# Will this change to a Trainium2 kernel pass its check?

The kernel runs 3 model parts in a row (gte, moonl, ernie) on the 8 cores of one Trainium2 chip. It is written with Tile and Bass and kept as a source tree under src/, which a build step joins into one file. The check builds it, runs it in the instruction-level simulator with the race detector on, and compares the outputs with a reference. The source before the change passes.

## The change

~~~diff
--- a/src/common/exchange.py
+++ b/src/common/exchange.py
@@ -2,7 +2,8 @@
 ARMS = 128
 SENT = 16
 FIRST_BITS = {1: 16, 2: 16, 3: 16, 4: 8, 5: 8, 6: 8, 7: 8}
-FIRST_GOT = sum(FIRST_BITS.values())
+FIRST_GOT_BY_DIE = [sum(n for r, n in FIRST_BITS.items() if r // 4 == d) for d in range(2)]
+FIRST_GOT = sum(FIRST_GOT_BY_DIE)
 GOT = 16
 def to_all(k, dst, src, arrived, sent, kind, pattern, **sizes):
     k.nc.gpsimd.remote_dma_broadcast_einops(dst, src, remote_sem=arrived, local_sem=sent, sizes=sizes or None, **{kind: pattern})
@@ -25,13 +26,16 @@
     first = PhysicalAddress.from_phys(logical_to_physical_core_id(arm.logical - arm.logical % 8))
     return first, get_dma_mask_from_physical(arm.pa.phys, first.phys)
 def to_first(k, slots, src, arrived):
+    pair = arrived if isinstance(arrived, tuple) else (arrived,)
+    gains = FIRST_GOT_BY_DIE if len(pair) > 1 else [FIRST_GOT]
     for arm in k.nc.gpsimd.switch_core_id(n=ARMS):
         r = arm.logical % 8
         if r:
             first, mask = route_to_first(arm)
             assert mask.bit_count() == FIRST_BITS[r], (arm.logical, mask)
-            k.nc.gpsimd.remote_dma(slots[r], src, remote_sem=arrived, local_sem=k.s.sent, pid=first.pnc, routing_id=first.rid, dma_engine_mask=mask)
-            k.nc.gpsimd.sem_inc(arrived, FIRST_GOT)
+            k.nc.gpsimd.remote_dma(slots[r], src, remote_sem=pair[r // 4 % len(pair)], local_sem=k.s.sent, pid=first.pnc, routing_id=first.rid, dma_engine_mask=mask)
+            for sem, n in zip(pair, gains):
+                k.nc.gpsimd.sem_inc(sem, n)
         if r == 0 or FIRST_BITS[r] < SENT:
             k.nc.gpsimd.sem_inc(k.s.sent, SENT - FIRST_BITS.get(r, 0))
 
--- a/src/common/fill.py
+++ b/src/common/fill.py
@@ -9,6 +9,8 @@
     def __call__(self, n):
         for _ in range(n):
             self.taken += next(self.steps, self) is not self
+    def beat(self, i, every):
+        self(i % every == every - 1)
     def to(self, n):
         self(n - self.taken)
     def rest(self):
--- a/src/common/sems.py
+++ b/src/common/sems.py
@@ -8,11 +8,11 @@
     "mtd", "op", "gt", "up", "ga", "hd", "dn", "pt", "su",
     "ro", "mt8", "mtp", "mtc", "lt", "la", "lx", "lz", "ltt", "rk", "rq", "qx", "lp", "kn", "ke", "qo_d", "qo_a", "ko", "rx", "y1", "y3",
     "fh", "fg", "fa", "fd", "fp", "fs", "mz",
-    "kp", "kev_a", "kev_d", "eq", "er", "erp", "es", "em", "emp", "ew", "ev", "en", "eo", "er2", "er3", "ex", "eg", "eh", "ed", "ef", "ey",
+    "kp", "kev_a", "kev_d", "ep", "er", "em", "ew", "en", "er3", "ex", "eh", "ed", "ef", "ey",
     "rwp", "rw", "rwa",
-    "hi", "xa", "xx1", "xp1_1", "xp1_2", "xp1_3", "l0", "xk", "xl", "xn", "xr", "xm", "xx2", "xp2_1", "xp2_2", "xp2_3", "l1", "xf1", "xp3_1", "xp3_2", "xp3_3", "xo", "xh", "x2A", "xf", "sent",
+    "hi", "xa", "xx1", "xp1_1", "xp1_2", "xp1_3", "l0", "xk", "xl", "xn", "xr", "xm", "xx2", "xp2_1", "xp2_2", "xp2_3", "l1", "l1b", "xf1", "xp3_1", "xp3_2", "xp3_3", "xo", "xh", "x2A", "xf", "sent",
     "s_mix", "s_x1", "s_part", "s_lat", "s_mmix", "s_h2", "s_mpart", "s_f1", "s_f2",
-    "done0", "done1", "done2",
+    "done0", "done1", "done1b", "done2",
 )
 def make(tc):
     s = SimpleNamespace(**{n: tc.alloc_semaphore(n) for n in NAMES})
--- a/src/ernie/attn.py
+++ b/src/ernie/attn.py
@@ -1,6 +1,6 @@
 from src.common.isa import ACT, ALU, AX, spread
 from src.common.stream import landed
-from src.ernie.config import COLS, NK, SCALE, SEQ, SPLIT
+from src.ernie.config import COLS, LESS, MAXIMA, MIXED, NEW_LESS, NK, SCALE, SCORES, SEQ, SPLIT, SUMS
 PARTS = ((6, 0, SPLIT), (7, SPLIT, NK - SPLIT))
 def bank(k, part):
     b, _, n = PARTS[part]
@@ -17,44 +17,46 @@
         pe.matmul(new[:, 8 * j : 8 * j + 8], e.eq6[:, 8, j : j + 1].to_broadcast([128, 128]), q, start=j == 0, stop=j == SEQ - 1)
     for part, (_, first, n) in enumerate(PARTS):
         for t in range(n):
+            k.fill(1)
             for j in range(SEQ):
                 last = pe.matmul(bank(k, part)[:, t, 8 * j : 8 * j + 8], e.kT[:, 11 * j + first + t, :], e.eq6[:, 0:8, j], start=t == 0 and j == 0, stop=t == n - 1 and j == SEQ - 1)
-        last.then_inc(s.es, 1)
+        last.then_inc(s.ep, 1)
     k.fill(6)
     pe.wait_ge(s.em, 4)
-    pe.transpose(k.bank.f32(4, 128, rows=(0, COLS)), e.m1[:], k.c.id_f[:]).then_inc(s.emp, 1)
+    pe.transpose(k.bank.f32(4, 128, rows=(0, COLS)), e.m1[:], k.c.id_f[:]).then_inc(s.ep, 1)
     k.fill(4)
     pe.wait_ge(s.em, 6)
     for part, (_, _, n) in enumerate(PARTS):
-        pe.matmul(bank(k, part), k.c.ones[:COLS, :], spread(e.dg[:], 1, n), start=False, stop=True, skip_group_check=True).then_inc(s.emp, 1)
-    pe.matmul(new, k.c.ones[:COLS, :], e.dg[:], start=False, stop=True, skip_group_check=True).then_inc(s.emp, 1)
+        pe.matmul(bank(k, part), k.c.ones[:COLS, :], spread(e.dg[:], 1, n), start=False, stop=True, skip_group_check=True).then_inc(s.ep, 1)
+    pe.matmul(new, k.c.ones[:COLS, :], e.dg[:], start=False, stop=True, skip_group_check=True).then_inc(s.ep, 1)
     k.fill(5)
     pe.wait_ge(s.ew, 2)
     for t in range(NK):
         last = pe.matmul(k.bank.f32(4, COLS), k.c.ones[:], e.pT[:, t, :], start=t == 0, stop=t == NK - 1)
-    last.then_inc(s.ev, 1)
+    last.then_inc(s.ep, 1)
     for j in range(SEQ):
+        k.fill(1)
         for t in range(NK):
             last = pe.matmul(k.bank.f32(6, COLS)[:, 8 * j : 8 * j + 8], e.vc[:, j, t, :], e.pT[:, t, 8 * j : 8 * j + 8], start=t == 0, stop=t == NK - 1)
-    last.then_inc(s.ev, 1)
-    k.fill(3)
+    last.then_inc(s.ep, 1)
+    k.fill.to(96)
 def act(k):
     act, e, s = k.nc.scalar, k.e, k.s
     for part, (_, first, n) in enumerate(PARTS):
-        act.wait_ge(s.emp, 2 + part)
+        act.wait_ge(s.ep, LESS[part])
         act.activation(e.pT[:, first : first + n, :], bank(k, part), ACT.Exp, scale=SCALE).then_inc(s.ew, 1)
-    act.wait_ge(s.emp, 4)
+    act.wait_ge(s.ep, NEW_LESS)
     act.activation(e.pn[:], k.bank.f32(5, COLS), ACT.Exp, scale=SCALE).then_inc(s.ew, 1)
 def dve(k):
     dve, e, s = k.nc.vector, k.e, k.s
     for part, dst in enumerate((e.m1, e.m2)):
-        dve.wait_ge(s.es, part + 1)
+        dve.wait_ge(s.ep, SCORES[part])
         dve.tensor_reduce(dst[:], bank(k, part).rearrange("p t c -> p c t"), axis=AX.X, op=ALU.max).then_inc(s.em, 1)
     dve.wait_ge(s.em, 1)
     dve.tensor_tensor(e.m1[:], e.m1[:], k.bank.f32(5, COLS), op=ALU.max).then_inc(s.em, 1)
     dve.wait_ge(s.em, 3)
     dve.tensor_tensor(e.m1[:], e.m1[:], e.m2[:], op=ALU.max).then_inc(s.em, 1)
-    dve.wait_ge(s.emp, 1)
+    dve.wait_ge(s.ep, MAXIMA)
     dve.tensor_reduce(e.m3[:], k.bank.f32(4, 128, rows=(0, COLS)), axis=AX.X, op=ALU.max).then_inc(s.em, 1)
     dve.wait_ge(s.em, 5)
     dve.tensor_scalar(e.dg[:], k.c.id[:COLS, :COLS], e.m3[:], -1.0, op0=ALU.mult, op1=ALU.mult).then_inc(s.em, 1)
@@ -63,11 +65,11 @@
     groups = lambda ap: ap.rearrange("p (j g) -> p j g", g=8)
     dve.wait_ge(s.ew, 3)
     dve.tensor_tensor(groups(e.pvn[:]), groups(e.pn[:]), spread(e.qk[:, 9, :], 2, 8), op=ALU.mult).then_inc(s.en, 1)
-    dve.wait_ge(s.ev, 1)
+    dve.wait_ge(s.ep, SUMS)
     dve.tensor_tensor(e.tot[:], k.bank.f32(4, COLS), e.pn[:], op=ALU.add).then_inc(s.en, 1)
     dve.wait_ge(s.en, 2)
     dve.reciprocal(e.tot[:], e.tot[:]).then_inc(s.en, 1)
-    dve.wait_ge(s.ev, 2)
+    dve.wait_ge(s.ep, MIXED)
     dve.tensor_tensor(e.pvn[:], k.bank.f32(6, COLS), e.pvn[:], op=ALU.add).then_inc(s.en, 1)
     dve.wait_ge(s.en, 4)
     dve.tensor_tensor(e.emix[:], e.pvn[:], e.tot[:], op=ALU.mult).then_inc(s.en, 1)
--- a/src/ernie/config.py
+++ b/src/ernie/config.py
@@ -4,4 +4,5 @@
 SPLIT = 6
 FT = 3
 SCALE = 0.088388348
+PROJ, SWAP, SCORES, MAXIMA, LESS, NEW_LESS, SUMS, MIXED, OUT, ROWS, TURNED, GATE, UP, DOWN, TOTAL = 1, 2, (3, 4), 5, (6, 7), 8, 9, 10, 11, 12, 13, 14, 15, 16, 17
 
--- a/src/ernie/mlp.py
+++ b/src/ernie/mlp.py
@@ -2,7 +2,7 @@
 from src.common.exchange import FIRST_GOT
 from src.common.isa import ACT, ALU
 from src.common.stream import landed
-from src.ernie.config import FT
+from src.ernie.config import DOWN, FT, GATE, TOTAL, UP
 def pe(k):
     pe, e, s = k.nc.tensor, k.e, k.s
     for name in ("ewg", "ewu", "ewd"):
@@ -13,25 +13,25 @@
         for f in range(FT):
             for t in range(8):
                 last = pe.matmul(out[:, f], w[:, t, f * 128 : f * 128 + 128], e.h2A[:, t, :], start=t == 0, stop=t == 7)
-        last.then_inc(s.eg, 1)
+        last.then_inc(s.ep, 1)
     pe.wait_ge(s.eh, 2)
     y = k.bank.f32(7, 192).rearrange("p (t n) -> p t n", t=8)
     for m in range(8):
         for f in range(FT):
             last = pe.matmul(y[:, m, :], e.ewd[:, f, m * 128 : m * 128 + 128], e.ehid[:, f, :], start=f == 0, stop=f == FT - 1)
-    last.then_inc(s.ed, 1)
+    last.then_inc(s.ep, 1)
 def act(k):
     act, e, s = k.nc.scalar, k.e, k.s
-    act.wait_ge(s.eg, 1)
+    act.wait_ge(s.ep, GATE)
     act.activation(e.eact[:], k.bank.f32(4, 72), ACT.Silu).then_inc(s.eh, 1)
-    act.wait_ge(s.ed, 1)
+    act.wait_ge(s.ep, DOWN)
     act.copy(e.epart[:], k.bank.f32(7, 192)).then_inc(s.ed, 1)
 def dve(k):
     dve, e, s = k.nc.vector, k.e, k.s
-    dve.wait_ge(s.eg, 2)
+    dve.wait_ge(s.ep, UP)
     dve.wait_ge(s.eh, 1)
     dve.tensor_tensor(e.ehid[:].rearrange("p f n -> p (f n)"), e.eact[:], k.bank.f32(5, 72), op=ALU.mult).then_inc(s.eh, 1)
-    dve.wait_ge(s.ed, 2)
+    dve.wait_ge(s.ed, 1)
     dve.tensor_copy(e.parts[:, 0, :], e.epart[:]).then_inc(s.ef, 1)
 def clear(k):
     k.nc.gpsimd.wait_ge(k.s.ko, 2)
@@ -42,7 +42,7 @@
     k.nc.gpsimd.wait_ge(k.s.ones, 7)
 def pool(k):
     e, s = k.e, k.s
-    k.nc.gpsimd.wait_ge(s.ed, 2)
+    k.nc.gpsimd.wait_ge(s.ed, 1)
     exchange.to_first(k, [e.parts[:, r, :] for r in range(8)], e.epart[:], s.xf)
 def finish_pe(k):
     pe, e, s = k.nc.tensor, k.e, k.s
@@ -50,8 +50,8 @@
     pe.wait_ge(s.xf, FIRST_GOT)
     for r in range(8):
         last = pe.matmul(k.bank.f32(6, 192), k.c.id[:], e.parts[:, r, :], start=r == 0, stop=r == 7)
-    last.then_inc(s.ey, 1)
-    pe.wait_ge(s.ey, 2)
+    last.then_inc(s.ep, 1)
+    pe.wait_ge(s.ey, 1)
     for half in range(2):
         for t in range(4):
             last = pe.transpose(k.bank.bf(4 + half, 512, rows=(0, 24))[:, t * 128 : t * 128 + 128], e.yT[:, 4 * half + t, :], k.c.id[:])
@@ -59,7 +59,7 @@
 def finish_dve(k):
     dve, e, s = k.nc.vector, k.e, k.s
     dve.wait_ge(s.x2A, FIRST_GOT)
-    dve.wait_ge(s.ey, 1)
+    dve.wait_ge(s.ep, TOTAL)
     out = e.yT[:].rearrange("p t (i r) -> p t r i", i=3)
     dve.tensor_tensor(out, k.bank.f32(6, 192).rearrange("p (t r i) -> p t r i", t=8, r=8), e.x2A[:].rearrange("p r (t i) -> p t r i", t=8), op=ALU.add).then_inc(s.ey, 1)
     dve.wait_ge(s.rwp, 4)
--- a/src/ernie/oproj.py
+++ b/src/ernie/oproj.py
@@ -4,6 +4,7 @@
 from src.common.isa import ACT, ALU, cast, spread
 from src.common.norms import act_rstd
 from src.common.stream import landed
+from src.ernie.config import OUT, ROWS, TURNED
 def out(k):
     return k.bank.f32(7, 48).rearrange("p (t n) -> p t n", t=8)
 def pe(k):
@@ -13,22 +14,22 @@
     for m in range(8):
         for g in range(8):
             last = pe.matmul(out(k)[:, m, :], e.ewo[:, g, m * 128 : m * 128 + 128], e.emix[:, g::8], start=g == 0, stop=g == 7)
-    last.then_inc(s.eo, 1)
-    k.fill(18)
+    last.then_inc(s.ep, 1)
+    k.fill(48)
     pe.wait_ge(s.nq, 6)
     for t in range(8):
         last = pe.matmul(k.bank.f32(5, 3), k.c.ones[:], e.esq2[:, t, :], start=t == 0, stop=t == 7)
     last.then_inc(s.ns, 1)
-    k.fill(6)
+    k.fill(24)
     pe.wait_ge(s.no, 7)
     for t in range(8):
         last = pe.transpose(k.bank.bf(4, 1024, rows=(0, 3))[:, t * 128 : t * 128 + 128], e.eh2[:, t, :], k.c.id[:])
-    last.then_inc(s.er2, 1)
-    k.fill.to(192)
+    last.then_inc(s.ep, 1)
+    k.fill.rest()
     pe.wait_ge(s.xh, GOT)
     for t in range(8):
         last = pe.transpose(k.bank.bf(6, 192)[:, 24 * t : 24 * t + 24], e.h2R[:, t * 128 : t * 128 + 128], k.c.id[:24, :24])
-    last.then_inc(s.er2, 1)
+    last.then_inc(s.ep, 1)
 def act(k):
     act, e, s = k.nc.scalar, k.e, k.s
     act.wait_ge(s.ex, 3)
@@ -37,7 +38,7 @@
     act_rstd(k, k.bank.f32(5, 3), 1024, k.c.eps[:, 1:2], 5, e.ers2[:])
 def dve(k):
     dve, e, s = k.nc.vector, k.e, k.s
-    dve.wait_ge(s.eo, 1)
+    dve.wait_ge(s.ep, OUT)
     dve.tensor_copy(e.xoS[:], out(k)[:, :, 3:6]).then_inc(s.ex, 1)
     dve.tensor_tensor(e.ex2[:], out(k)[:, :, 0:3], e.x6[:, 0], op=ALU.add).then_inc(s.ex, 1)
     dve.wait_ge(s.ex, 2)
@@ -51,11 +52,11 @@
     dve.tensor_tensor(e.eh2[:], e.exg2[:], spread(e.ers2[:], 1, 8), op=ALU.mult).then_inc(s.no, 1)
 def dve_rows(k):
     dve, e, s = k.nc.vector, k.e, k.s
-    dve.wait_ge(s.er2, 1)
+    dve.wait_ge(s.ep, ROWS)
     dve.tensor_copy(e.hrow[:], k.bank.bf(4, 1024, rows=(0, 3))).then_inc(s.er3, 1)
 def dve_all(k):
     dve, e, s = k.nc.vector, k.e, k.s
-    dve.wait_ge(s.er2, 2)
+    dve.wait_ge(s.ep, TURNED)
     dve.tensor_copy(e.h2A[:].rearrange("p t n -> p (t n)"), k.bank.bf(6, 192)).then_inc(s.er3, 1)
 def pool(k):
     pool, e, s = k.nc.gpsimd, k.e, k.s
--- a/src/ernie/qkv.py
+++ b/src/ernie/qkv.py
@@ -2,6 +2,7 @@
 from src.common.isa import ACT, ALU, cast, spread
 from src.common.norms import act_rstd
 from src.common.stream import landed
+from src.ernie.config import PROJ, SWAP
 def act(k):
     act, e, s = k.nc.scalar, k.e, k.s
     act.wait_ge(s.y3, 1)
@@ -23,10 +24,11 @@
         w, first = ((e.ewq, 128 * j), (e.ewk, 0), (e.ewv, 0))[max(0, j - 7)]
         for t in range(8):
             last = pe.matmul(ps[:, j], w[:, t, first : first + 128], e.eh6[:, :, t, :], start=t == 0, stop=t == 7)
-    last.then_inc(s.eq, 1)
+            k.fill.beat(t, 5)
+    last.then_inc(s.ep, 1)
     k.fill(3)
     pe.wait_ge(s.er, 1)
-    pe.matmul(k.bank.f32(5, 54), k.c.swap_f[:], e.qk[:, 0:9].rearrange("p j n -> p (j n)"), start=True, stop=True).then_inc(s.erp, 1)
+    pe.matmul(k.bank.f32(5, 54), k.c.swap_f[:], e.qk[:, 0:9].rearrange("p j n -> p (j n)"), start=True, stop=True).then_inc(s.ep, 1)
     k.fill(2)
 def dve(k):
     dve, e, s = k.nc.vector, k.e, k.s
@@ -35,11 +37,13 @@
     dve.wait_ge(s.ng, 5)
     dve.wait_ge(s.nr, 5)
     dve.tensor_tensor(e.eh6[:], e.exg[:], spread(e.ers[:].rearrange("p (s n) -> p s n", s=2), 2, 8), op=ALU.mult).then_inc(s.no, 1)
-    dve.wait_ge(s.eq, 1)
+def dve_turn(k):
+    dve, e, s = k.nc.vector, k.e, k.s
+    dve.wait_ge(s.ep, PROJ)
     dve.tensor_copy(e.qk[:].rearrange("p j n -> p (j n)"), k.bank.f32(4, 60)).then_inc(s.er, 1)
     dve.wait_ge(s.er, 1)
     dve.tensor_scalar(e.et[:], e.qk[:, 0:9], k.c.ecs[:, 0:1], None, op0=ALU.mult).then_inc(s.er, 1)
     dve.wait_ge(s.er, 2)
-    dve.wait_ge(s.erp, 1)
+    dve.wait_ge(s.ep, SWAP)
     dve.scalar_tensor_tensor(e.eq6[:].rearrange("p j n -> p (j n)"), k.bank.f32(5, 54), k.c.ecs[:, 1:2], e.et[:].rearrange("p j n -> p (j n)"), op0=ALU.mult, op1=ALU.add).then_inc(s.er, 1)
 
--- a/src/moonl/first.py
+++ b/src/moonl/first.py
@@ -45,6 +45,7 @@
     for f in range(len(HIDDEN)):
         for i in range(8):
             last = pe.matmul(out[:, i], m.mwd[:, f, i * 128 : i * 128 + 128], m.fhid[:, f, :], start=f == 0 and i == 0, stop=f == len(HIDDEN) - 1 and i == 7)
+        k.fill(1)
     last.then_inc(s.fd, 1)
     k.fill(24)
 def act(k):
--- a/src/moonl/plan.py
+++ b/src/moonl/plan.py
@@ -1,6 +1,6 @@
 from src.common.arena import ACTS, ACTS_END, END, KB, LAND, LAND_END, W1, W2, W3, stack
 from src.common.isa import BF, F32, P
-KEEP = stack(LAND + 16 * KB, LAND_END, ("land1", (64, 8, 1024), BF), ("latA", (P, 8, 2, 64), BF), ("krA", (96, 8, 64), BF), ("qA", (96, 8, 128), BF))
+KEEP = stack(LAND + 16 * KB, LAND_END, ("land1", (64, 4, 1024), BF), ("land1b", (64, 4, 1024), BF), ("latA", (P, 8, 2, 64), BF), ("krA", (96, 8, 64), BF), ("qA", (96, 8, 128), BF))
 MLP = {**stack(W1, W2, ("mwd", (P, 6, 1024), BF)), **stack(W2, W3, ("mwg", (P, 8, 704), BF), ("mwu", (P, 8, 704), BF))}
 OUT = stack(W3 + 34 * KB, END, ("mwo", (P, 8, 1024), BF))
 IN = stack(W3, W3 + 34 * KB, ("wq9", (P, 9, 12, 128), BF), ("wkv", (P, 8, 288), BF), ("lift", (P, 2, 2, 128), BF), ("tab", (64, 2, 16), BF), ("tab8", (64, 2, 8, 16), BF))
--- a/src/moonl/rows.py
+++ b/src/moonl/rows.py
@@ -1,4 +1,7 @@
 from src.common import exchange
+from src.common.exchange import FIRST_GOT_BY_DIE
+def landing(k, r):
+    return (k.m.land1, k.m.land1b)[r // 4][:, r % 4, :]
 def half(k, x):
     return k.bank.bf(2 + x, 512, rows=(0, 64))
 def pe(k):
@@ -19,9 +22,15 @@
     dve, m, s = k.nc.vector, k.m, k.s
     dve.wait_ge(s.rw, 3)
     dve.wait_ge(s.rwa, 1)
-    dve.tensor_copy(m.land1[:, 0, :], m.mrows[:]).then_inc(s.rw, 1)
+    dve.tensor_copy(landing(k, 0), m.mrows[:]).then_inc(s.rw, 1)
 def pool(k):
     k.nc.gpsimd.wait_ge(k.s.rw, 3)
     k.nc.gpsimd.wait_ge(k.s.rwa, 1)
-    exchange.to_first(k, [k.m.land1[:, r, :] for r in range(8)], k.m.mrows[:], k.s.l1)
+    exchange.to_first(k, [landing(k, r) for r in range(8)], k.m.mrows[:], (k.s.l1, k.s.l1b))
+def pool_done(k):
+    pool, s = k.nc.gpsimd, k.s
+    pool.wait_ge(s.rw, 4)
+    for arrived, n, done in ((s.l1, FIRST_GOT_BY_DIE[0], s.done1), (s.l1b, FIRST_GOT_BY_DIE[1], s.done1b)):
+        pool.wait_ge(arrived, n)
+        pool.sem_inc(done, 1)
 
--- a/src/schedule.py
+++ b/src/schedule.py
@@ -38,9 +38,8 @@
     items += [gate(s.s_lat, 4 * SENT), gate(s.mz, 1)] + m_loads.down_w(k) + e_loads.key_value_w(k)
     items += [gate(s.kev_a, 8), gate(s.kev_d, 9)] + e_loads.queries(k)
     items += [gate(s.s_mmix, SENT)] + values
-    out = e_loads.out_w(k)
-    items += [gate(s.s_f1, 3 * SENT), gate(s.s_h2, 3 * SENT)] + out[:2]
-    items += [gate(s.s_f2, 4 * SENT)] + out[2:] + e_loads.gate_w(k) + e_loads.down_w(k) + e_loads.up_w(k)
+    items += [gate(s.s_f2, 4 * SENT)] + e_loads.out_w(k)
+    items += e_loads.gate_w(k) + e_loads.up_w(k) + e_loads.down_w(k)
     return items
 def sp(k):
     nc, s = k.nc, k.s
@@ -78,13 +77,10 @@
     m_oproj.pool(k)
     m_first.pool(k)
     e_oproj.pool(k)
-    m_mlp.pool(k, (0, 1))
+    m_mlp.pool(k, (0, 1, 2))
     e_mlp.pool(k)
-    m_mlp.pool(k, (2,))
     m_rows.pool(k)
-    nc.gpsimd.wait_ge(s.rw, 4)
-    nc.gpsimd.wait_ge(s.l1, FIRST_GOT)
-    nc.gpsimd.sem_inc(s.done1, 1)
+    m_rows.pool_done(k)
     for sem, sends in ((s.s_mpart, 3), (s.s_f1, 3), (s.s_f2, 4), (s.sent, 7)):
         nc.gpsimd.wait_ge(sem, sends * SENT)
 def pe(k):
@@ -117,7 +113,6 @@
     e_attn.pe(k)
     e_oproj.pe(k)
     e_mlp.pe(k)
-    k.fill.rest()
     m_rows.pe(k)
     e_mlp.finish_pe(k)
 def act(k):
@@ -139,12 +134,10 @@
     e_qkv.act(k)
     m_mlp.act_up(k, (0,))
     e_attn.act(k)
-    m_mlp.act_up(k, (1,))
+    m_mlp.act_up(k, (1, 2))
     e_oproj.act(k)
-    m_mlp.act_up(k, (2,), back=False)
-    m_mlp.act_parts(k, (0, 1))
+    m_mlp.act_parts(k, (0, 1, 2))
     e_mlp.act(k)
-    m_mlp.act_parts(k, (2,))
     m_rows.act(k)
     e_mlp.finish_act(k)
 def dve(k):
@@ -164,13 +157,13 @@
     m_oproj.dve(k)
     m_first.dve(k)
     e_qkv.dve(k)
+    m_mlp.dve_up(k, (0,))
+    e_qkv.dve_turn(k)
     e_attn.dve(k)
-    m_mlp.dve_up(k, (0,))
     e_attn.dve_mix(k)
+    m_mlp.dve_up(k, (1, 2))
     e_oproj.dve(k)
-    m_mlp.dve_up(k, (1,))
     e_oproj.dve_rows(k)
-    m_mlp.dve_up(k, (2,))
     e_oproj.dve_all(k)
     e_mlp.dve(k)
     m_mlp.dve_sum(k, (0, 1, 2))
@@ -185,15 +178,18 @@
     s = k.s
     k.ga, k.ma = g_attn.describe(k), m_attn.describe(k)
     placed = [t[:] for part in (k.c, k.g, k.m, k.e) for t in vars(part).values()] + [k.bank.all[:]]
-    rows = {s.done0: k.g.land0[:], s.done1: k.m.land1[:]}
+    rows = {s.done0: k.g.land0[:], s.done1: k.m.land1[:], s.done1b: k.m.land1b[:]}
     done = {(sem, 1): [t] for sem, t in rows.items()} | {(s.done2, 2): [t for t in placed if all(t.tensor.name != r.tensor.name for r in rows.values())]}
     with tc.tile_critical(name="layers", done=done):
         for program in (sp, pool, pe, act, dve):
             program(k)
     out = outs[0][:, :].rearrange("(j r) d -> j r d", r=8)
+    out1 = outs[1][:, :].rearrange("(i r) d -> i r d", r=8)
     with tc.If(k.pid == 0):
-        nc.sync.dma_start(out[16:80], k.g.land0[0:64])
-        nc.sync.dma_start(out[0:16], k.g.land0[64:80])
-        nc.sync.dma_start(outs[1][:, :].rearrange("(i r) d -> i r d", r=8), k.m.land1[:])
+        for r in range(8):
+            nc.sync.dma_start(out[16:80, r], k.g.land0[0:64, r])
+            nc.sync.dma_start(out[0:16, r], k.g.land0[64:80, r])
+        for r in range(8):
+            nc.sync.dma_start(out1[:, r], m_rows.landing(k, r))
     nc.scalar.dma_start(outs[2][:, :], k.e.erows[:])
 
~~~

## Review

The diff reorders the engine programs in src/schedule.py, merges many semaphores into s.ep and splits land1 and its counter l1. This read of src/schedule.py, the file with the most moved calls, asks in which order POOL runs the layer functions and where m_mlp.pool, e_mlp.pool and m_rows.pool stand.

~~~text
$ cat -n src/schedule.py | sed -n '18,97p'
18	from src.gte import rows as g_rows
19	from src.gte import turn as g_turn
20	from src.moonl import attn as m_attn
21	from src.moonl import first as m_first
22	from src.moonl import inp as m_inp
23	from src.moonl import lift as m_lift
24	from src.moonl import loads as m_loads
25	from src.moonl import mlp as m_mlp
26	from src.moonl import oproj as m_oproj
27	from src.moonl import plan as m_plan
28	from src.moonl import proj as m_proj
29	from src.moonl import reorder as m_reorder
30	from src.moonl import rows as m_rows
31	def loads(k):
32	    s, gate = k.s, stream.gate
33	    values = e_loads.values(k)
34	    items = g_loads.own(k) + g_loads.up_w(k) + g_loads.down_w(k) + m_loads.queries(k)
35	    items += [gate(s.s_mix, 2 * SENT)] + m_loads.latent(k)
36	    items += [gate(s.s_x1, 3 * SENT)] + m_loads.out_w(k) + m_loads.gate_up_w(k)
37	    items += [gate(s.s_part, 3 * SENT), gate(s.dn, 4)] + e_loads.keys(k)
38	    items += [gate(s.s_lat, 4 * SENT), gate(s.mz, 1)] + m_loads.down_w(k) + e_loads.key_value_w(k)
39	    items += [gate(s.kev_a, 8), gate(s.kev_d, 9)] + e_loads.queries(k)
40	    items += [gate(s.s_mmix, SENT)] + values
41	    out = e_loads.out_w(k)
42	    items += [gate(s.s_f1, 3 * SENT), gate(s.s_h2, 3 * SENT)] + out[:2]
43	    items += [gate(s.s_f2, 4 * SENT)] + out[2:] + e_loads.gate_w(k) + e_loads.down_w(k) + e_loads.up_w(k)
44	    return items
45	def sp(k):
46	    nc, s = k.nc, k.s
47	    first = g_loads.inputs(k) + g_loads.out_w(k) + g_loads.gate_w(k)
48	    stream.issue(k, first, window=sems.RING)
49	    k.pid = nc.sync.partition_id()
50	    rest = loads(k)
51	    k.at = stream.places(first + rest)
52	    stream.issue(k, rest, len(first))
53	    nc.sync.wait_ge(s.rw, 2)
54	    nc.sync.wait_ge(s.l0, FIRST_GOT)
55	    nc.sync.nop().then_inc(s.done0, 1)
56	def pool(k):
57	    nc, s = k.nc, k.s
58	    consts.pool(k)
59	    g_qkv.pool_fill(k)
60	    g_qkv.pool(k, k.g.wkh, k.g.wk, "wk")
61	    g_turn.pool(k)
62	    g_qkv.pool(k, k.g.wqh, k.g.wq, "wq")
63	    exchange.hello(k)
64	    consts.pool_loads(k)
65	    attention.pool(k, k.ga)
66	    g_attn.pool(k)
67	    g_oproj.pool(k)
68	    m_reorder.pool(k)
69	    m_first.pool_clear(k)
70	    g_mlp.pool(k)
71	    m_inp.pool(k)
72	    m_proj.pool(k)
73	    m_lift.pool(k)
74	    g_rows.pool(k)
75	    attention.pool(k, k.ma)
76	    e_mlp.clear(k)
77	    m_attn.pool(k)
78	    m_oproj.pool(k)
79	    m_first.pool(k)
80	    e_oproj.pool(k)
81	    m_mlp.pool(k, (0, 1))
82	    e_mlp.pool(k)
83	    m_mlp.pool(k, (2,))
84	    m_rows.pool(k)
85	    nc.gpsimd.wait_ge(s.rw, 4)
86	    nc.gpsimd.wait_ge(s.l1, FIRST_GOT)
87	    nc.gpsimd.sem_inc(s.done1, 1)
88	    for sem, sends in ((s.s_mpart, 3), (s.s_f1, 3), (s.s_f2, 4), (s.sent, 7)):
89	        nc.gpsimd.wait_ge(sem, sends * SENT)
90	def pe(k):
91	    k.pid_pe = k.nc.tensor.partition_id()
92	    k.nc.tensor.wait_ge(k.s.ones, 1)
93	    warm.keep(k, 6, 7)
94	    g_turn.pe(k, (0, 1, 2))
95	    g_turn.pe_biases(k)
96	    g_qkv.pe(k, 0)
97	    g_turn.pe(k, (3, 4))
~~~

The lines gave POOL's order: m_first.pool 79, e_oproj.pool 80, m_mlp.pool(0,1) 81, e_mlp.pool 82, m_mlp.pool(2,) 83, then m_rows.pool 84; the old out_w gates at 42-43 are s_f1, s_h2 and s_f2. This read of the next 80 lines of schedule.py, still following the diff's hunks, asks what order PE, ACT and DVE follow around the moved m_mlp and e_ calls.

~~~text
$ cat -n src/schedule.py | sed -n '98,177p'
98	    g_turn.pe_tables(k)
99	    g_qkv.pe(k, 1)
100	    g_qkv.pe(k, 2)
101	    g_qkv.pe_values(k)
102	    g_attn.pe(k, k.ga)
103	    g_turn.pe_own(k)
104	    params.pe(k)
105	    g_oproj.pe(k)
106	    g_mlp.pe(k)
107	    m_inp.pe(k)
108	    m_proj.pe(k)
109	    g_rows.pe(k)
110	    e_keys.pe(k)
111	    m_lift.pe(k)
112	    m_attn.pe(k, k.ma)
113	    m_oproj.pe(k)
114	    k.fill.give(m_mlp.steps(k))
115	    m_first.pe(k)
116	    e_qkv.pe(k)
117	    e_attn.pe(k)
118	    e_oproj.pe(k)
119	    e_mlp.pe(k)
120	    k.fill.rest()
121	    m_rows.pe(k)
122	    e_mlp.finish_pe(k)
123	def act(k):
124	    consts.act_loads(k)
125	    k.nc.scalar.preload_act_table_set("natural_log_exp_and_others")
126	    g_turn.act(k)
127	    g_qkv.act(k)
128	    attention.act(k, k.ga)
129	    g_turn.act_own(k)
130	    g_oproj.act(k)
131	    g_mlp.act(k)
132	    m_inp.act(k)
133	    m_proj.act(k)
134	    e_keys.act(k)
135	    m_lift.act(k)
136	    attention.act(k, k.ma)
137	    m_oproj.act(k)
138	    m_first.act(k)
139	    e_qkv.act(k)
140	    m_mlp.act_up(k, (0,))
141	    e_attn.act(k)
142	    m_mlp.act_up(k, (1,))
143	    e_oproj.act(k)
144	    m_mlp.act_up(k, (2,), back=False)
145	    m_mlp.act_parts(k, (0, 1))
146	    e_mlp.act(k)
147	    m_mlp.act_parts(k, (2,))
148	    m_rows.act(k)
149	    e_mlp.finish_act(k)
150	def dve(k):
151	    k.pid_dve = k.nc.vector.partition_id()
152	    g_turn.dve(k)
153	    g_qkv.dve(k)
154	    attention.dve(k, k.ga)
155	    params.dve(k)
156	    g_oproj.dve(k)
157	    g_mlp.dve(k)
158	    m_inp.dve(k)
159	    m_proj.dve(k)
160	    g_rows.dve(k)
161	    e_keys.dve(k)
162	    m_lift.dve(k)
163	    attention.dve(k, k.ma)
164	    m_oproj.dve(k)
165	    m_first.dve(k)
166	    e_qkv.dve(k)
167	    e_attn.dve(k)
168	    m_mlp.dve_up(k, (0,))
169	    e_attn.dve_mix(k)
170	    e_oproj.dve(k)
171	    m_mlp.dve_up(k, (1,))
172	    e_oproj.dve_rows(k)
173	    m_mlp.dve_up(k, (2,))
174	    e_oproj.dve_all(k)
175	    e_mlp.dve(k)
176	    m_mlp.dve_sum(k, (0, 1, 2))
177	    m_mlp.dve_last(k)
~~~

The diff gates out_w on s_f2 alone and drops s_f1 and s_h2, and splits l1 and merges counts into ep; this grep asks which lines of src name s_f1, s_f2, s_h2, xo, xh, xf, x2A, xf1, l1, rw, ex and ed.

~~~text
$ grep -rnE '\bs\.(s_f1|s_f2|s_h2|xo|xh|xf|x2A|xf1|l1|rw|ex|ed)\b' src
src/gte/rows.py:11:    dve.tensor_copy(g.rows[:], k.bank.bf(7, 768, rows=(0, 80))).then_inc(s.rw, 1)
src/gte/rows.py:12:    dve.wait_ge(s.rw, 1)
src/gte/rows.py:13:    dve.tensor_copy(g.land0[:, 0, :], g.rows[:]).then_inc(s.rw, 1)
src/gte/rows.py:15:    k.nc.gpsimd.wait_ge(k.s.rw, 1)
src/ernie/mlp.py:22:    last.then_inc(s.ed, 1)
src/ernie/mlp.py:27:    act.wait_ge(s.ed, 1)
src/ernie/mlp.py:28:    act.copy(e.epart[:], k.bank.f32(7, 192)).then_inc(s.ed, 1)
src/ernie/mlp.py:34:    dve.wait_ge(s.ed, 2)
src/ernie/mlp.py:45:    k.nc.gpsimd.wait_ge(s.ed, 2)
src/ernie/mlp.py:46:    exchange.to_first(k, [e.parts[:, r, :] for r in range(8)], e.epart[:], s.xf)
src/ernie/mlp.py:50:    pe.wait_ge(s.xf, FIRST_GOT)
src/ernie/mlp.py:61:    dve.wait_ge(s.x2A, FIRST_GOT)
src/ernie/oproj.py:28:    pe.wait_ge(s.xh, GOT)
src/ernie/oproj.py:34:    act.wait_ge(s.ex, 3)
src/ernie/oproj.py:41:    dve.tensor_copy(e.xoS[:], out(k)[:, :, 3:6]).then_inc(s.ex, 1)
src/ernie/oproj.py:42:    dve.tensor_tensor(e.ex2[:], out(k)[:, :, 0:3], e.x6[:, 0], op=ALU.add).then_inc(s.ex, 1)
src/ernie/oproj.py:43:    dve.wait_ge(s.ex, 2)
src/ernie/oproj.py:44:    dve.wait_ge(s.xo, GOT)
src/ernie/oproj.py:45:    dve.tensor_tensor(e.ex2[:], e.ex2[:], e.xoR[:], op=ALU.add).then_inc(s.ex, 1)
src/ernie/oproj.py:46:    dve.wait_ge(s.ex, 3)
src/ernie/oproj.py:63:    pool.wait_ge(s.ex, 1)
src/ernie/oproj.py:64:    exchange.to_partner(k, e.xoR[:], e.xoS[:], s.xo, s.sent)
src/ernie/oproj.py:66:    exchange.to_all(k, e.h2R[:], e.hrow[:], s.xh, s.sent, "repeat", "R i n -> S (R i) n")
src/ernie/oproj.py:67:    exchange.to_first(k, [e.x2A[:, r, :] for r in range(8)], flat(e.ex2), s.x2A)
src/ernie/keys.py:10:    pe.wait_ge(s.rw, 1)
src/moonl/first.py:27:    exchange.to_die(k, [(x, m.hF[:, SLOT.index(x)], m.hF[:, OWN], s.xf1) for x in range(1, 4)], s.s_f1)
src/moonl/first.py:36:    pe.wait_ge(s.xf1, 3 * GOT)
src/moonl/first.py:77:                        (3, m.frecv[:, 2, 0], m.fpart[:, three], s.xp3_3), (3, m.frecv[:, 2, 1], m.fpart[:, two], s.xp3_3)], s.s_f2)
src/moonl/rows.py:17:    k.nc.vector.tensor_copy(k.m.mrows[:, 0:512], half(k, 0)).then_inc(k.s.rw, 1)
src/moonl/rows.py:20:    dve.wait_ge(s.rw, 3)
src/moonl/rows.py:22:    dve.tensor_copy(m.land1[:, 0, :], m.mrows[:]).then_inc(s.rw, 1)
src/moonl/rows.py:24:    k.nc.gpsimd.wait_ge(k.s.rw, 3)
src/moonl/rows.py:26:    exchange.to_first(k, [k.m.land1[:, r, :] for r in range(8)], k.m.mrows[:], k.s.l1)
src/moonl/oproj.py:51:    exchange.to_die(k, [(x, k.m.h2[:, x], k.m.h2[:, 0], k.s.xx2) for x in range(1, 4)], k.s.s_h2)
src/schedule.py:42:    items += [gate(s.s_f1, 3 * SENT), gate(s.s_h2, 3 * SENT)] + out[:2]
src/schedule.py:43:    items += [gate(s.s_f2, 4 * SENT)] + out[2:] + e_loads.gate_w(k) + e_loads.down_w(k) + e_loads.up_w(k)
src/schedule.py:53:    nc.sync.wait_ge(s.rw, 2)
src/schedule.py:85:    nc.gpsimd.wait_ge(s.rw, 4)
src/schedule.py:86:    nc.gpsimd.wait_ge(s.l1, FIRST_GOT)
src/schedule.py:88:    for sem, sends in ((s.s_mpart, 3), (s.s_f1, 3), (s.s_f2, 4), (s.sent, 7)):
~~~

Order is shown at lines 110-177; s_f2 comes from src/moonl/first.py:77, s_h2 from src/moonl/oproj.py:51, s_f1 from src/moonl/first.py:27. From the dropped gate and swapped loads in the diff, this grep asks where each tile of ernie and moonl is placed and what shares its bytes, including ewo, h2, hF, fpart and land1.

~~~text
$ grep -rnE 'stack\(|\("(ewo|h2|hF|fpart|land1|ewg|ewu|ewd|mrows)"|^(W1|W2|W3|LAND|ACTS|END|KB|ACTS_END|LAND_END)|LAND_END|ACTS_END' src
src/gte/plan.py:1:from src.common.arena import ACTS, ACTS_END, KB, LAND, W0, W1, W2, W3, stack
src/gte/plan.py:3:KEEP = stack(LAND, LAND + 16 * KB, ("land0", (80, 8, 768), BF), ("recv", (40, 8, 192), BF))
src/gte/plan.py:4:MLP = stack(W0, W1, ("wg", (P, 6, 768), BF), ("wu", (P, 6, 768), BF), ("wd", (P, 6, 768), BF))
src/gte/plan.py:5:WO = stack(W1, W2, ("woA", (P, 4, 768), BF), ("woB", (P, 2, 768), BF))
src/gte/plan.py:6:IN = stack(
src/gte/plan.py:11:ATT = stack(
src/gte/plan.py:12:    ACTS, ACTS_END,
src/gte/plan.py:16:OWN = stack(ACTS_END - 3 * KB, ACTS_END, ("xo", (80, 768), BF), ("xoT", (P, 6, 80), BF))
src/gte/plan.py:17:ACT = stack(
src/gte/plan.py:18:    ACTS + 1920, ACTS_END - 3 * KB,
src/ernie/mlp.py:8:    for name in ("ewg", "ewu", "ewd"):
src/ernie/plan.py:1:from src.common.arena import ACTS_END, END, KB, W0, W1, W2, W3, stack
src/ernie/plan.py:5:KEEP = {**stack(LATER, LATER + 2 * KB, ("h2R", (24, 1024), BF)), **stack(LATER + 2 * KB, LATER + 5 * KB, ("parts", (P, 8, 192), BF)), **stack(LATER + 5 * KB, LATER + 6 * KB, ("x2A", (P, 8, 24), F32))}
src/ernie/plan.py:6:KEYS = stack(W0, W1, ("kc", (P, 6, 11, 128), BF))
src/ernie/plan.py:7:QUERIES = stack(W0, W0 + 22 * KB, ("ewq", (P, 8, 1024), BF), ("ewu", (P, 8, 384), BF))
src/ernie/plan.py:8:GATE = stack(W0 + 22 * KB, W1, ("ewg", (P, 8, 384), BF))
src/ernie/plan.py:9:CACHE = stack(W3, W3 + 34 * KB, ("kT", (P, 66, 128), BF), ("vc", (P, 6, 11, 128), BF))
src/ernie/plan.py:10:SMALL = stack(W2 + 22 * KB, W3, ("ewk", (P, 8, 128), BF), ("ewv", (P, 8, 128), BF), ("ewd", (P, 3, 1024), BF), ("hrow", (3, 1024), BF))
src/ernie/plan.py:11:OUT = stack(W3 + 34 * KB, END, ("ewo", (P, 8, 1024), BF))
src/ernie/plan.py:12:PARTNER = stack(moonl.BASE, moonl.ACT["x2"][0], ("x6", (P, 2, 8, 3), BF), ("xoR", (P, 8, 3), F32))
src/ernie/plan.py:13:ACTS = stack(
src/ernie/plan.py:14:    moonl.FIRST_END, ACTS_END,
src/ernie/plan.py:20:ROWS = stack(moonl.ACT["mhid"][0], moonl.ACT["mpart"][0], ("erows", (24, 1024), BF))
src/ernie/loads.py:15:    return pieces("ewd", k.e.ewd[:], by_row(k, "ernie_w_down"), 3)
src/ernie/loads.py:19:    return pieces("ewo", k.e.ewo[:], by_row(k, "ernie_w_o"), 2)
src/ernie/loads.py:21:    return pieces("ewg", k.e.ewg[:], by_row(k, "ernie_w_gate"), 4)
src/ernie/loads.py:23:    return pieces("ewu", k.e.ewu[:], by_row(k, "ernie_w_up"), 4)
src/moonl/plan.py:1:from src.common.arena import ACTS, ACTS_END, END, KB, LAND, LAND_END, W1, W2, W3, stack
src/moonl/plan.py:3:KEEP = stack(LAND + 16 * KB, LAND_END, ("land1", (64, 8, 1024), BF), ("latA", (P, 8, 2, 64), BF), ("krA", (96, 8, 64), BF), ("qA", (96, 8, 128), BF))
src/moonl/plan.py:4:MLP = {**stack(W1, W2, ("mwd", (P, 6, 1024), BF)), **stack(W2, W3, ("mwg", (P, 8, 704), BF), ("mwu", (P, 8, 704), BF))}
src/moonl/plan.py:5:OUT = stack(W3 + 34 * KB, END, ("mwo", (P, 8, 1024), BF))
src/moonl/plan.py:6:IN = stack(W3, W3 + 34 * KB, ("wq9", (P, 9, 12, 128), BF), ("wkv", (P, 8, 288), BF), ("lift", (P, 2, 2, 128), BF), ("tab", (64, 2, 16), BF), ("tab8", (64, 2, 8, 16), BF))
src/moonl/plan.py:8:ATT = stack(
src/moonl/plan.py:9:    BASE, ACTS_END,
src/moonl/plan.py:15:ACT = stack(
src/moonl/plan.py:16:    BASE, ACTS_END,
src/moonl/plan.py:17:    ("mixR", (64, 8, 128), BF), ("x2", (P, 8, 64), F32), ("xg2", (P, 8, 64), F32), ("rs2", (P, 64), F32), ("h2", (P, 4, 8, 64), BF),
src/moonl/plan.py:20:LATE = {**stack(ACT["xg2"][0], ACT["rs2"][0], ("mu", (P, 512), F32)), **stack(ACT["mact"][0], ACT["mhid"][0], ("mrows", (64, 1024), BF)),
src/moonl/plan.py:21:        **stack(ACT["mpart"][0], ACT["mrecv"][0], ("sq2", (P, 8, 64), BF)), **stack(ACT["mrecv"][0], ACT["y1T"][0], ("mixT", (P, 8, 64), BF))}
src/moonl/plan.py:22:FIRST = stack(ATT["mix"][0] + KB, ACTS_END, ("hF", (P, 4, 36), F32), ("frecv", (P, 3, 2, 24), BF), ("fact", (P, 72), F32), ("fhid", (P, 6, 12), BF), ("fpart", (P, 4, 24), BF), ("fu", (P, 2, 24), F32))
(45 lines in all)
~~~

The schedule names s_f2 as the gate that the diff keeps. This read of src/moonl/first.py, named by the grep at lines 27, 36 and 77, asks what that engine program has waited for before s_f2 can reach 4 sends, and where the fills in pe stand.

~~~text
$ cat -n src/moonl/first.py | sed -n '1,80p'
1	from src.common import exchange
2	from src.common.exchange import GOT
3	from src.common.isa import ALU, BF, spread
4	from src.common.norms import TABLES
5	from src.common.stream import landed
6	from src.moonl.config import CFG, FIRST, HIDDEN
7	SLOT = (1, 0, 2, 3)
8	OWN = SLOT.index(0)
9	N = 8 * FIRST
10	COLS = len(SLOT) * FIRST
11	def normed(k):
12	    return k.m.hF[:, :, 0 : N // 2].bitcast(BF).rearrange("p b (t n) -> p b t n", t=8)
13	def residual(k):
14	    return k.m.hF[:, :, N // 2 : N // 2 + N]
15	def down(k):
16	    return k.bank.f32(6, 8 * COLS).rearrange("p (m b n) -> p b m n", m=8, b=len(SLOT))
17	def columns(ap):
18	    return ap.rearrange("p (t n) -> p t n", t=8)
19	def dve_copy(k):
20	    k.nc.vector.tensor_copy(columns(residual(k)[:, OWN]), k.m.x2[:, :, 0:FIRST]).then_inc(k.s.fh, 1)
21	def dve_norm(k):
22	    m, s = k.m, k.s
23	    k.nc.vector.tensor_tensor(normed(k)[:, OWN], m.xg2[:, :, 0:FIRST], spread(m.rs2[:, 0:FIRST], 1, 8), op=ALU.mult).then_inc(s.fh, 1)
24	def pool_send(k):
25	    m, s = k.m, k.s
26	    k.nc.gpsimd.wait_ge(s.fh, 2)
27	    exchange.to_die(k, [(x, m.hF[:, SLOT.index(x)], m.hF[:, OWN], s.xf1) for x in range(1, 4)], s.s_f1)
28	def pool_clear(k):
29	    k.nc.gpsimd.wait_ge(k.s.op, 1)
30	    k.nc.gpsimd.memset(k.m.mwd[:, 5], 0.0).then_inc(k.s.mz, 1)
31	def pe(k):
32	    pe, m, s = k.nc.tensor, k.m, k.s
33	    for name in ("mwg", "mwu", "mwd"):
34	        landed(k, pe, name)
35	    pe.wait_ge(s.fh, 2)
36	    pe.wait_ge(s.xf1, 3 * GOT)
37	    for w, b in ((m.mwg, 4), (m.mwu, 5)):
38	        out = k.bank.f32(b, len(HIDDEN) * COLS).rearrange("p (f b n) -> p f b n", f=len(HIDDEN), b=len(SLOT))
39	        for f, first in enumerate(HIDDEN):
40	            for t in range(8):
41	                last = pe.matmul(out[:, f], w[:, t, first : first + 128], normed(k)[:, :, t, :], start=t == 0, stop=t == 7)
42	        last.then_inc(s.fg, 1)
43	    pe.wait_ge(s.fa, 2)
44	    out = k.bank.f32(6, 8 * COLS).rearrange("p (m c) -> p m c", m=8)
45	    for f in range(len(HIDDEN)):
46	        for i in range(8):
47	            last = pe.matmul(out[:, i], m.mwd[:, f, i * 128 : i * 128 + 128], m.fhid[:, f, :], start=f == 0 and i == 0, stop=f == len(HIDDEN) - 1 and i == 7)
48	    last.then_inc(s.fd, 1)
49	    k.fill(24)
50	def act(k):
51	    act, m, s = k.nc.scalar, k.m, k.s
52	    act.preload_act_table(CFG.FUNC)
53	    act.wait_ge(s.fg, 1)
54	    act.activation(m.fact[:], k.bank.f32(4, len(HIDDEN) * COLS), CFG.FUNC).then_inc(s.fa, 1)
55	    act.preload_act_table_set(TABLES)
56	def dve(k):
57	    dve, m, s = k.nc.vector, k.m, k.s
58	    dve.wait_ge(s.fg, 2)
59	    dve.wait_ge(s.fa, 1)
60	    dve.tensor_tensor(m.fhid[:].rearrange("p f c -> p (f c)"), m.fact[:], k.bank.f32(5, len(HIDDEN) * COLS), op=ALU.mult).then_inc(s.fa, 1)
61	    dve.wait_ge(s.fd, 1)
62	    dve.tensor_copy(m.fpart[:].rearrange("p b (m n) -> p b m n", m=8), down(k)).then_inc(s.fp, 1)
63	    for j, x in enumerate((0, 1)):
64	        b = SLOT.index(x)
65	        dve.tensor_tensor(columns(m.fu[:, j]), columns(residual(k)[:, b]), down(k)[:, b], op=ALU.add).then_inc(s.fs, 1)
66	    flat = lambda ap: ap.rearrange("p j n -> p (j n)")
67	    for x in range(1, 4):
68	        dve.wait_ge(s.fs, x + 1)
69	        dve.wait_ge((s.xp3_1, s.xp3_2, s.xp3_3)[x - 1], 2 * GOT if x == 3 else GOT)
70	        out = k.e.x6[:].rearrange("p j t n -> p (j t n)") if x == 3 else flat(m.fu[:])
71	        dve.tensor_tensor(out, flat(m.fu[:]), flat(m.frecv[:, x - 1]), op=ALU.add).then_inc(s.y3 if x == 3 else s.fs, 1)
72	def pool(k):
73	    m, s = k.m, k.s
74	    k.nc.gpsimd.wait_ge(s.fp, 1)
75	    two, three = SLOT.index(2), SLOT.index(3)
76	    exchange.to_die(k, [(1, m.frecv[:, 0], m.fpart[:, 0:2], s.xp3_1), (2, m.frecv[:, 1], m.fpart[:, two : three + 1], s.xp3_2),
77	                        (3, m.frecv[:, 2, 0], m.fpart[:, three], s.xp3_3), (3, m.frecv[:, 2, 1], m.fpart[:, two], s.xp3_3)], s.s_f2)
~~~

The stacks show mwo and ewo both at W3 + 34 KB; s_f2 follows first.py 48, 61-62, 74-77, after the mwo reader's place on PE. Those lines do not show h2's waits or the fill's content. Schedule line 114 hands m_mlp.steps to k.fill: what do the steps wait for?

~~~text
$ cat -n src/moonl/mlp.py | sed -n '1,80p'
1	from src.common import exchange, mlp, norms
2	from src.common.exchange import GOT
3	from src.common.isa import ALU
4	from src.moonl.config import CFG
5	G0, D0, P0 = 6, 4, 3
6	def steps(k):
7	    pe, m, s = k.nc.tensor, k.m, k.s
8	    pe.wait_ge(s.no, 5)
9	    pe.wait_ge(s.xx2, 3 * GOT)
10	    for g in range(len(CFG.GROUPS)):
11	        yield from mlp.up_steps(k, CFG, m.h2[:], m.mwg, m.mwu, g, G0)
12	    yield from mlp.down_steps(k, CFG, m.mhid, m.mwd, G0)
13	def act_up(k, groups, back=True):
14	    k.nc.scalar.preload_act_table(CFG.FUNC)
15	    for g in groups:
16	        mlp.up_act(k, CFG, k.m.mact, g, G0)
17	    if back:
18	        k.nc.scalar.preload_act_table_set(norms.TABLES)
19	def act_parts(k, runs):
20	    for j in runs:
21	        mlp.part_act(k, CFG, k.m.mpart, j, D0)
22	def dve_up(k, groups):
23	    for g in groups:
24	        mlp.up_dve(k, CFG, k.m.mact, k.m.mhid, g, G0)
25	def dve_sum(k, runs):
26	    m, s = k.m, k.s
27	    mlp.sum_dve(k, CFG, m.x2[:].rearrange("p t n -> p (t n)"), m.mrecv, m.mu[:], (s.xp2_1, s.xp2_2, s.xp2_3), 3, runs)
28	def dve_last(k):
29	    dve, m, s = k.nc.vector, k.m, k.s
30	    dve.wait_ge(s.su, 6)
31	    dve.wait_ge(s.dn, D0 + 4)
32	    dve.tensor_tensor(m.y1T[:].rearrange("p t n -> p (t n)"), mlp.out(k, CFG, 0), m.mu[:], op=ALU.add).then_inc(s.y1, 1)
33	def pool(k, runs):
34	    m, s = k.m, k.s
35	    for j in runs:
36	        x = CFG.ORDER[j]
37	        k.nc.gpsimd.wait_ge(s.pt, P0 + j + 1)
38	        exchange.to_die(k, [(x, m.mrecv[:, x - 1], m.mpart[:, x - 1], (s.xp2_1, s.xp2_2, s.xp2_3)[x - 1])], s.s_mpart)
~~~

The steps wait for no 5 and xx2 3*GOT and come from common mlp.up_steps and mlp.down_steps, both called with the offset G0; the step count and banks are not in these lines. This read of src/common/mlp.py, imported at line 1 there, asks which banks and waits the up, down, act and dve parts have.

~~~text
$ cat -n src/common/mlp.py | sed -n '1,80p'
1	from src.common.isa import ALU
2	SLOTS = 4
3	def bank(k, cfg, b, j):
4	    n = SLOTS * cfg.TOK
5	    return k.bank.f32(b, n, at=j * n)
6	def whole(k, cfg, b, g):
7	    return k.bank.f32(b, len(cfg.GROUPS[g]) * SLOTS * cfg.TOK)
8	def out(k, cfg, slot):
9	    return k.bank.f32(cfg.DOWN + slot, cfg.KT * cfg.TOK)
10	def up_steps(k, cfg, xp, wg, wu, g, g0):
11	    pe, s = k.nc.tensor, k.s
12	    if g >= 2:
13	        pe.wait_ge(s.hd, g0 + g - 1)
14	    for w, b, sem in ((wg, g % 2, s.gt), (wu, 2 + g % 2, s.up)):
15	        for j, f in enumerate(cfg.GROUPS[g]):
16	            first = cfg.TILES[f]
17	            dst = bank(k, cfg, b, j).rearrange("p (s n) -> p s n", s=SLOTS)
18	            for t in range(cfg.KT):
19	                last = pe.matmul(dst, w[:, t, first : first + 128], xp[:, :, t, :], start=t == 0, stop=t == cfg.KT - 1)
20	                if t == cfg.KT - 1 and f == cfg.GROUPS[g][-1]:
21	                    last.then_inc(sem, 1)
22	                yield
23	def up_act(k, cfg, buf, g, g0):
24	    act, s = k.nc.scalar, k.s
25	    src = whole(k, cfg, g % 2, g)
26	    act.wait_ge(s.gt, g0 + g + 1)
27	    if g >= 2:
28	        act.wait_ge(s.hd, g0 + g - 1)
29	    act.activation(buf[:, g % 2, : src.shape[1]], src, cfg.FUNC).then_inc(s.ga, 1)
30	def up_dve(k, cfg, buf, hid, g, g0):
31	    dve, s = k.nc.vector, k.s
32	    src, tiles = whole(k, cfg, 2 + g % 2, g), cfg.GROUPS[g]
33	    dve.wait_ge(s.up, g0 + g + 1)
34	    dve.wait_ge(s.ga, g0 + g + 1)
35	    dst = hid[:, tiles[0] : tiles[-1] + 1, :].rearrange("p m n -> p (m n)")
36	    dve.tensor_tensor(dst, buf[:, g % 2, : src.shape[1]], src, op=ALU.mult).then_inc(s.hd, 1)
37	def down_steps(k, cfg, hid, wd, g0):
38	    pe, s = k.nc.tensor, k.s
39	    for slot in cfg.ORDER:
40	        ps = out(k, cfg, slot)
41	        for g, tiles in enumerate(cfg.GROUPS):
42	            if slot == cfg.ORDER[0]:
43	                pe.wait_ge(s.hd, g0 + (max(g + 1, len(cfg.GROUPS) - 1) if cfg.DOWN < 4 else g + 1))
44	            for f in tiles:
45	                for m in range(cfg.KT):
46	                    last = pe.matmul(ps[:, m * cfg.TOK : (m + 1) * cfg.TOK], wd[:, f, m * 128 : (m + 1) * 128], hid[:, f, slot * cfg.TOK : (slot + 1) * cfg.TOK],
47	                                     start=f == 0 and m == 0, stop=f == len(cfg.TILES) - 1 and m == cfg.KT - 1)
48	                    if f == len(cfg.TILES) - 1 and m == cfg.KT - 1:
49	                        last.then_inc(s.dn, 1)
50	                    yield
51	def part_act(k, cfg, part, j, d0):
52	    act, s = k.nc.scalar, k.s
53	    x = cfg.ORDER[j]
54	    act.wait_ge(s.dn, d0 + j + 1)
55	    act.copy(part[:, x - 1], out(k, cfg, x)).then_inc(s.pt, 1)
56	def sum_dve(k, cfg, x, recv, u, arrived, u0, runs=range(SLOTS - 1)):
57	    dve, s = k.nc.vector, k.s
58	    for j in runs:
59	        slot = cfg.ORDER[j]
60	        dve.wait_ge(arrived[slot - 1], 16)
61	        if j:
62	            dve.wait_ge(s.su, u0 + j)
63	        dve.tensor_tensor(u, u if j else x, recv[:, slot - 1], op=ALU.add).then_inc(s.su, 1)
~~~

Up steps use banks 0-3 and down steps wait hd, with dve_up(1,2) placed before e_oproj.dve, so the order looks serviceable. The diff renames counters to ep and moves ey by one: which src lines still use the old names?

~~~text
$ grep -rnE '^ *(LATER|FIRST_END|BASE|W0,|W0|LAND|KB|ACTS|END)\b.*=|\bs\.(eq|erp|es|emp|ev|eo|er2|eg|ey)\b|LATE\b|DOWN *=|DOWN=|GROUPS *=|ORDER *=|HIDDEN *=|GROUPS=|mlp\.clear|RING *=' src
src/gte/config.py:5:HIDDEN = [128 * f for f in range(6)]
src/gte/config.py:6:GROUPS = [(f,) for f in range(6)]
src/gte/config.py:10:CFG = SimpleNamespace(KT=KT, TOK=TOK, TILES=HIDDEN, GROUPS=GROUPS, FUNC=FUNC, DOWN=4, ORDER=(1, 2, 3, 0))
src/gte/loads.py:3:ORDER = (1, 2, 3, 4, 0)
src/ernie/mlp.py:16:        last.then_inc(s.eg, 1)
src/ernie/mlp.py:25:    act.wait_ge(s.eg, 1)
src/ernie/mlp.py:31:    dve.wait_ge(s.eg, 2)
src/ernie/mlp.py:53:    last.then_inc(s.ey, 1)
src/ernie/mlp.py:54:    pe.wait_ge(s.ey, 2)
src/ernie/mlp.py:62:    dve.wait_ge(s.ey, 1)
src/ernie/mlp.py:64:    dve.tensor_tensor(out, k.bank.f32(6, 192).rearrange("p (t r i) -> p t r i", t=8, r=8), e.x2A[:].rearrange("p r (t i) -> p t r i", t=8), op=ALU.add).then_inc(s.ey, 1)
src/ernie/attn.py:22:        last.then_inc(s.es, 1)
src/ernie/attn.py:25:    pe.transpose(k.bank.f32(4, 128, rows=(0, COLS)), e.m1[:], k.c.id_f[:]).then_inc(s.emp, 1)
src/ernie/attn.py:29:        pe.matmul(bank(k, part), k.c.ones[:COLS, :], spread(e.dg[:], 1, n), start=False, stop=True, skip_group_check=True).then_inc(s.emp, 1)
src/ernie/attn.py:30:    pe.matmul(new, k.c.ones[:COLS, :], e.dg[:], start=False, stop=True, skip_group_check=True).then_inc(s.emp, 1)
src/ernie/attn.py:35:    last.then_inc(s.ev, 1)
src/ernie/attn.py:39:    last.then_inc(s.ev, 1)
src/ernie/attn.py:44:        act.wait_ge(s.emp, 2 + part)
src/ernie/attn.py:46:    act.wait_ge(s.emp, 4)
src/ernie/attn.py:51:        dve.wait_ge(s.es, part + 1)
src/ernie/attn.py:57:    dve.wait_ge(s.emp, 1)
src/ernie/attn.py:66:    dve.wait_ge(s.ev, 1)
src/ernie/attn.py:70:    dve.wait_ge(s.ev, 2)
src/ernie/plan.py:4:LATER = moonl.KEEP["latA"][0]
src/ernie/plan.py:13:ACTS = stack(
src/ernie/qkv.py:26:    last.then_inc(s.eq, 1)
src/ernie/qkv.py:29:    pe.matmul(k.bank.f32(5, 54), k.c.swap_f[:], e.qk[:, 0:9].rearrange("p j n -> p (j n)"), start=True, stop=True).then_inc(s.erp, 1)
src/ernie/qkv.py:38:    dve.wait_ge(s.eq, 1)
src/ernie/qkv.py:43:    dve.wait_ge(s.erp, 1)
src/ernie/oproj.py:16:    last.then_inc(s.eo, 1)
src/ernie/oproj.py:26:    last.then_inc(s.er2, 1)
src/ernie/oproj.py:31:    last.then_inc(s.er2, 1)
src/ernie/oproj.py:40:    dve.wait_ge(s.eo, 1)
src/ernie/oproj.py:54:    dve.wait_ge(s.er2, 1)
src/ernie/oproj.py:58:    dve.wait_ge(s.er2, 2)
src/ernie/keys.py:2:GROUPS = [list(range(g, min(g + 4, 66))) for g in range(0, 66, 4)]
src/moonl/config.py:4:HIDDEN = [128 * f for f in range(5)] + [576]
src/moonl/config.py:5:GROUPS = [(0, 1), (2, 3), (4, 5)]
src/moonl/config.py:10:CFG = SimpleNamespace(KT=KT, TOK=TOK, TILES=HIDDEN, GROUPS=GROUPS, FUNC=FUNC, DOWN=0, ORDER=(1, 3, 2, 0))
src/moonl/plan.py:7:BASE = ACTS + 1920 + 960 + 1536
(49 lines in all)
~~~

Every line shown lies inside ernie if it uses a counter that the diff merges into ep, and the diff rewrites it; ey stays, and mlp.py:64 still adds to it; groups are 3 pairs of 6 tiles with ORDER (1, 3, 2, 0), DOWN 0. PE must not reach the first down step, which waits hd, before DVE's dve_mix inputs exist. Which fill lines stand before MIXED, and which lines use er?

~~~text
$ grep -rnE '\bfill\b|Fill|taken|self\.steps|\bs\.er\b' src
src/gte/mlp.py:1:from src.common import exchange, fill, mlp, norms, warm
src/gte/mlp.py:18:        fill.run(mlp.up_steps(k, CFG, g.x1T[:], g.wg, g.wu, j, 0))
src/gte/mlp.py:19:    fill.run(mlp.down_steps(k, CFG, g.hid, g.wd, 0))
src/ernie/attn.py:11:    pe.wait_ge(s.er, 3)
src/ernie/attn.py:23:    k.fill(6)
src/ernie/attn.py:26:    k.fill(4)
src/ernie/attn.py:31:    k.fill(5)
src/ernie/attn.py:40:    k.fill(3)
src/ernie/qkv.py:17:    k.fill(6)
src/ernie/qkv.py:27:    k.fill(3)
src/ernie/qkv.py:28:    pe.wait_ge(s.er, 1)
src/ernie/qkv.py:30:    k.fill(2)
src/ernie/qkv.py:39:    dve.tensor_copy(e.qk[:].rearrange("p j n -> p (j n)"), k.bank.f32(4, 60)).then_inc(s.er, 1)
src/ernie/qkv.py:40:    dve.wait_ge(s.er, 1)
src/ernie/qkv.py:41:    dve.tensor_scalar(e.et[:], e.qk[:, 0:9], k.c.ecs[:, 0:1], None, op0=ALU.mult).then_inc(s.er, 1)
src/ernie/qkv.py:42:    dve.wait_ge(s.er, 2)
src/ernie/qkv.py:44:    dve.scalar_tensor_tensor(e.eq6[:].rearrange("p j n -> p (j n)"), k.bank.f32(5, 54), k.c.ecs[:, 1:2], e.et[:].rearrange("p j n -> p (j n)"), op0=ALU.mult, op1=ALU.add).then_inc(s.er, 1)
src/ernie/oproj.py:17:    k.fill(18)
src/ernie/oproj.py:22:    k.fill(6)
src/ernie/oproj.py:27:    k.fill.to(192)
src/moonl/first.py:49:    k.fill(24)
src/schedule.py:3:from src.common import exchange, fill, warm
src/schedule.py:114:    k.fill.give(m_mlp.steps(k))
src/schedule.py:120:    k.fill.rest()
src/schedule.py:183:    k = SimpleNamespace(tc=tc, nc=nc, ins=ins, outs=outs, s=sems.make(tc), bank=arena.Banks(nc), tables=consts.tables(nc), fill=fill.Fill())
src/common/fill.py:4:class Fill:
src/common/fill.py:8:        self.steps, self.taken = steps, 0
src/common/fill.py:11:            self.taken += next(self.steps, self) is not self
src/common/fill.py:13:        self(n - self.taken)
src/common/fill.py:15:        run(self.steps)
~~~

Fills before MIXED come to 24+6 (first.py), 6+10+3+2 (qkv), 11+6+4+5+6 (attn), 83 in all, below the 96 up steps, and er is waited by DVE and PE. The send counter s_h2 keeps no waiter in the diff; this read of src/moonl/oproj.py, found at line 51, asks what guards that send and h2.

~~~text
$ cat -n src/moonl/oproj.py | sed -n '1,56p'
1	from src.common import exchange, warm
2	from src.common.consts import col
3	from src.common.exchange import GOT
4	from src.common.isa import ALU, cast
5	from src.common.norms import rms_act, rms_dve, rms_pe
6	from src.common.stream import landed
7	from src.moonl import first
8	from src.moonl.inp import x
9	def out(k):
10	    return k.bank.f32(0, 512).rearrange("p (t n) -> p t n", t=8)
11	def pe(k):
12	    pe, m, s = k.nc.tensor, k.m, k.s
13	    landed(k, pe, "mwo")
14	    pe.wait_ge(s.dg, 16)
15	    pe.wait_ge(s.nm, 5)
16	    warm.keep(k, 6, 5)
17	    pe.wait_ge(s.xm, GOT)
18	    for r in range(8):
19	        last = pe.transpose(k.bank.bf(6, 512)[:, 64 * r : 64 * r + 64], m.mixR[:, r, :], k.c.id[:64, :64])
20	    last.then_inc(s.mtd, 1)
21	    warm.keep(k, 2, 5)
22	    pe.wait_ge(s.mtd, 4)
23	    for j in range(8):
24	        for r in range(8):
25	            last = pe.matmul(out(k)[:, j, :], m.mwo[:, r, j * 128 : j * 128 + 128], m.mixT[:, r, :], start=r == 0, stop=r == 7)
26	    last.then_inc(s.op, 1)
27	    warm.keep(k, 4, 5)
28	    rms_pe(k, 2, 1, m.sq2[:], k.bank.f32(1, 64), range(8))
29	    warm.keep(k, 7, 5)
30	def act(k):
31	    m = k.m
32	    k.nc.scalar.wait_ge(k.s.mtd, 3)
33	    k.nc.scalar.copy(m.mixT[:].rearrange("p r n -> p (r n)"), k.bank.bf(6, 512)).then_inc(k.s.mtd, 1)
34	    k.nc.scalar.wait_ge(k.s.rx, 2)
35	    rms_act(k, 2, 1, m.x2[:], m.sq2[:], m.rs2[:], k.bank.f32(1, 64), 8, k.c.eps[:, 1:2])
36	def dve(k):
37	    dve, m, s = k.nc.vector, k.m, k.s
38	    dve.wait_ge(s.op, 2)
39	    for a, b in ((0, 5), (6, 7)):
40	        dve.tensor_tensor(m.x2[:, a : b + 1], out(k)[:, a : b + 1], x(k, a, b), op=ALU.add).then_inc(s.rx, 1)
41	    dve.wait_ge(s.rx, 2)
42	    dve.tensor_tensor(m.xg2[:], m.x2[:], cast(col(k, "moonl_g_m"), 64), op=ALU.mult).then_inc(s.ng, 1)
43	    first.dve_copy(k)
44	    dve.wait_ge(s.ng, 4)
45	    dve.wait_ge(s.nr, 4)
46	    first.dve_norm(k)
47	    rms_dve(k, 2, 1, m.xg2[:], m.rs2[:], m.h2[:, 0])
48	def pool(k):
49	    first.pool_send(k)
50	    k.nc.gpsimd.wait_ge(k.s.no, 5)
51	    exchange.to_die(k, [(x, k.m.h2[:, x], k.m.h2[:, 0], k.s.xx2) for x in range(1, 4)], k.s.s_h2)
~~~

POOL sends h2 after no 5 with s_h2 as the send counter; those lines contain no wait on s_h2, and the diff removes the gate that waited on it, the lone wait in the src grep. Following that dropped gate, do the docs say what becomes of a sender's counter nobody waits for when the critical section or kernel ends?

~~~text
$ grep -rnE 'local_sem|in.flight|outstanding|(end|exit)s? of (the |a )?(kernel|program|critical)|kernel (end|exit)|not waited|nobody waits|never waited|unwaited|(sem|semaphore)s? (is |are |be )?(clear|reset|reus|free|releas)|(clear|reset|reus|free|releas)\w* (the |its |all |every )?sem' docs
(library or docs, not printed)
~~~

The grep pointed to docs/trainium-docs/programming-models/02-tile.md: 161 is about counters listed in done, 171 names, among the cases for which Tile has no rule, a REBASE that comes while a GpSimd DMA is unfinished, 319 says that neither a Sync dependency nor tc.strict_bb_all_engine_barrier() waits until a send with local_sem= has ended. Reading around 161-172: must the section itself wait for each send, as the lost s_h2 gate did?

~~~text
$ cat -n docs/trainium-docs/programming-models/02-tile.md | sed -n '146,178p'
(library or docs, not printed)
~~~

The page says the body must itself wait for a DMA whose counter is not listed in done; s_h2 is unlisted and loses its gate. The other orders worked through come out; stream.issue and exchange.to_die stay unread. Does the check report the unwaited s_h2 increments?

## Verdict

1. Counters merged into ep: PE adds 1 to 17 in program order, matching config (PROJ 1 to TOTAL 17). ed and ey drop by one with their PE increments; closed.
2. Fill order: steps before MIXED are 24+6+6+10+3+2+11+6+4+5+6 = 83, below the 96 up steps (3 groups x 2 x 2 x 8). The first 32 are issued before PE waits for dve_turn, so dve_up(0) can run. dve_up(1,2) precedes e_oproj.dve, so the down steps' hd waits are met; no cycle found.
3. Banks: the fill uses 0-3 and the e_ code read uses 4-7; e_mlp.act now follows all act_parts.
4. ewo lies on mwo (W3 + 34 KB). s_f2 follows fp, fd and PE's earlier m_oproj.pe, so this overwrite stays ordered.
5. land1 split: 16+16+16 = 48 and 8x4 = 32 are the full counts per die; done1 and done1b are both listed.
6. Swapped ewu and ewd: stream.issue was not read; open, likely harmless.
7. Main risk: m_oproj.pool sends h2 with s_h2 (oproj.py 51). The lone wait was the gate in schedule.py 42, now removed; s_f2 is another counter, and the final list at line 88 (s_mpart, s_f1, s_f2, sent) omits s_h2. Tile's page requires the body to wait for such a DMA. Its increments are likely unordered with the end-of-kernel clear: semaphore race. The detector's treatment was not read, so this is weighed as likely.

Forecast: semaphore race.

## The check

~~~text
tile_stack_gte_moonl_ernie.py: 45 modules, 1893 lines
E   concourse.bass_interp.WorkerRaceCondition: Worker process crashed during simulation: 3 (exit code 1), 5 (exit code 1), 6 (exit code 1), 7 (exit code 1), 8 (exit code 1)
E   Worker 3 raised bass_rust.SemaphoreRace: Pool (I-9484) clears semaphore 224:s_h2 from 48 to 0 but is not ordered after these increments of it, which may then land after it:
E     Pool (I-2917) (incremented it to 16)
E     Pool (I-2918) (incremented it to 32)
E     Pool (I-2919) (incremented it to 48)
E   (The other workers' errors are in this exception's `raised`, and on stderr.)
1 failed
~~~

## Finding the cause

The check does report it: on worker 3, Pool clears s_h2 unordered with the increments to 16, 32 and 48. Following the named counter, this grep over the changed src asks which lines still name s_h2 and where the closing list of send waits now stands.

~~~text
$ grep -rnE '\bs_h2\b|s_mpart|sends \* SENT|s_f2, 4' src
src/moonl/proj.py:68:        pool.wait_ge(sem, sends * SENT)
src/moonl/mlp.py:38:        exchange.to_die(k, [(x, m.mrecv[:, x - 1], m.mpart[:, x - 1], (s.xp2_1, s.xp2_2, s.xp2_3)[x - 1])], s.s_mpart)
src/moonl/oproj.py:51:    exchange.to_die(k, [(x, k.m.h2[:, x], k.m.h2[:, 0], k.s.xx2) for x in range(1, 4)], k.s.s_h2)
src/schedule.py:41:    items += [gate(s.s_f2, 4 * SENT)] + e_loads.out_w(k)
src/schedule.py:84:    for sem, sends in ((s.s_mpart, 3), (s.s_f1, 3), (s.s_f2, 4), (s.sent, 7)):
src/schedule.py:85:        nc.gpsimd.wait_ge(sem, sends * SENT)
src/common/sems.py:14:    "s_mix", "s_x1", "s_part", "s_lat", "s_mmix", "s_h2", "s_mpart", "s_f1", "s_f2",
~~~

The lines show s_h2 declared, sent on in src/moonl/oproj.py:51 and absent from the closing list at src/schedule.py:84. The message speaks for worker 3 and points to further errors on stderr: do the messages of workers 5 to 8 in check.log name s_h2 alone or other counters or memory too?

~~~text
$ grep -rnE 'SemaphoreRace|RaceCondition|clears semaphore|incremented it to' check.log
29:bass_rust.SemaphoreRace: Pool (I-9484) clears semaphore 224:s_h2 from 48 to 0 but is not ordered after these increments of it, which may then land after it:
46:bass_rust.SemaphoreRace: Pool (I-9484) clears semaphore 224:s_h2 from 48 to 0 but is not ordered after these increments of it, which may then land after it:
63:bass_rust.SemaphoreRace: Pool (I-9484) clears semaphore 224:s_h2 from 48 to 0 but is not ordered after these increments of it, which may then land after it:
80:bass_rust.SemaphoreRace: Pool (I-9484) clears semaphore 224:s_h2 from 48 to 0 but is not ordered after these increments of it, which may then land after it:
97:bass_rust.SemaphoreRace: Pool (I-9484) clears semaphore 224:s_h2 from 48 to 0 but is not ordered after these increments of it, which may then land after it:
114:E   concourse.bass_interp.WorkerRaceCondition: Worker process crashed during simulation: 3 (exit code 1), 5 (exit code 1), 6 (exit code 1), 7 (exit code 1), 8 (exit code 1)
115:E   Worker 3 raised bass_rust.SemaphoreRace: Pool (I-9484) clears semaphore 224:s_h2 from 48 to 0 but is not ordered after these increments of it, which may then land after it:
116:E     Pool (I-2917) (incremented it to 16)
117:E     Pool (I-2918) (incremented it to 32)
118:E     Pool (I-2919) (incremented it to 48)
~~~

Each SemaphoreRace line that the grep found in check.log names s_h2 alone; the increments to 16, 32 and 48 are listed once, under worker 3's message at line 115. Three sends of 16 are also the gate's old value. Does a wait for 3 sends of s_h2 in Pool's closing list at src/schedule.py:84 order the clear and let the check pass?

The message says that Pool clears s_h2 from 48 to 0 with no order after the increments to 16, 32 and 48. These belong to the three sends of h2 in src/moonl/oproj.py:51, where to_die gets s_h2 as the send counter; 3 x 16 = 48. Before the change, the gate on s_h2 in schedule.py line 42 made the load queue wait for 48. The hunk in loads() removed that gate with the one on s_f1, leaving s_f2. The grep over src now shows no wait on s_h2. Pool's closing list (line 84) still waits for s_mpart, s_f1, s_f2 and sent, which is why s_f1 survives its lost gate, but it omits s_h2. The sends' increments may therefore land after Pool's clear of s_h2.

~~~diff
--- a/src/schedule.py
+++ b/src/schedule.py
@@ -81,7 +81,7 @@
     e_mlp.pool(k)
     m_rows.pool(k)
     m_rows.pool_done(k)
-    for sem, sends in ((s.s_mpart, 3), (s.s_f1, 3), (s.s_f2, 4), (s.sent, 7)):
+    for sem, sends in ((s.s_h2, 3), (s.s_mpart, 3), (s.s_f1, 3), (s.s_f2, 4), (s.sent, 7)):
         nc.gpsimd.wait_ge(sem, sends * SENT)
 def pe(k):
     k.pid_pe = k.nc.tensor.partition_id()
~~~

The check likely passes: Pool waits for s_h2 to reach 48 before it leaves the section, so the clear follows the three increments. The loads keep their single s_f2 gate. The remaining risk is a further race or mismatch hidden behind the first error, since the workers stopped there.

~~~text
tile_stack_gte_moonl_ernie.py: 45 modules, 1893 lines
Relative error of output 0 in the simulator: 3.685e-03
Relative error of output 1 in the simulator: 6.470e-03
Relative error of output 2 in the simulator: 8.159e-03
1 passed
~~~

## Why

In src/moonl/oproj.py:51, Pool sends h2 three times with s_h2 as the send counter. Before the change, a gate in loads() of src/schedule.py waited for 3 * SENT on s_h2; the change removed it, and the grep over the changed src showed no wait on that counter. The check's exception names five workers, and worker 3's SemaphoreRace says that Pool clears s_h2 from 48 to 0 without being ordered after the increments to 16, 32 and 48. Adding (s.s_h2, 3) to Pool's closing list of waits was the only further edit, and the check then passed with the rest of the change kept.

Here the clear of s_h2 raced when no wait covered its three sends, and the check passed both with the gate in loads() and with a wait in Pool's closing list.

Read before the verdict: src/schedule.py:18-97, src/schedule.py:98-177, src/moonl/first.py:1-80, src/moonl/mlp.py:1-80, src/common/mlp.py:1-80, src/moonl/oproj.py:1-56, docs/trainium-docs/programming-models/02-tile.md:146-178.
